# Will this change to a Trainium2 kernel pass its check?

The kernel runs 3 model parts in a row (fastc, vitl, phimoe) on the 8 cores of one Trainium2 chip. It is written with Tile and Bass and kept as a source tree under src/, which a build step joins into one file. The check builds it, runs it in the instruction-level simulator with the race detector on, and compares the outputs with a reference. The source before the change passes.

## The change

~~~diff
--- a/src/common/memory.py
+++ b/src/common/memory.py
@@ -113,6 +113,7 @@
     "ph_last_hid": (60928, "mlp", "mlp"),
     "ph_share": (12800, "mlp", "pattend"),
     "ph_shares": (22528, "mlp", "pattend"),
+    "vl_y10": (10240, "pattend", "leave"),
     "ph_xT": (15680, "pattend", "pattend"),
     "ph_c": (15936, "pattend", "pattend"),
     "ph_sq": (16448, "pattend", "pattend"),
@@ -135,10 +136,10 @@
     "ph_stats": (22144, "pattend", "pattend"),
     "ph_mix": (22176, "pattend", "leave"),
     "ph_mix_all": (26624, "pattend", "leave"),
-    "vl_y10": (10240, "leave", "leave"),
-    "vl_y11": (11264, "leave", "leave"),
-    "vl_y12": (11776, "leave", "leave"),
-    "vl_y13": (12032, "leave", "leave"),
+    "vl_y11": (10752, "leave", "leave"),
+    "vl_y12": (11264, "leave", "leave"),
+    "vl_y13": (11776, "leave", "leave"),
+    "vl_y14": (12032, "leave", "leave"),
     "ph_mixT": (13376, "leave", "leave"),
     "ph_y2": (14400, "leave", "leave"),
     "ph_y2_all": (27648, "leave", "leave"),
--- a/src/phimoe/attend.py
+++ b/src/phimoe/attend.py
@@ -18,7 +18,7 @@
     s_new = dve.did(nc.vector.tensor_tensor(h.s_new[:, :], ps, h.mask[:, :], ALU.add))
     dve.wait(pe.did(last))
     sT = dve.did(nc.vector.tensor_copy(out=h.sT[:, :, :], in_=by_key.rearrange("p t h b -> p t (h b)")))
-    own.down(2)
+    own.down(4)
     pe.wait(sT)
     for t in range(2):
         last = nc.tensor.transpose(m.arena.bank(6)[0:64, 256 + t * 128 : 384 + t * 128], h.sT[:, t, :], h.ident32[:, :])
@@ -46,7 +46,7 @@
     dve.wait(pe.did(nc.tensor.transpose(ps[0:OWN, 128:192], h.Pn[:, 256:272], m.const.ident[0:64, 0:64])))
     dve.did(nc.vector.tensor_copy(out=h.PT_new[:, :], in_=ps[0:OWN, 128:192]))
     t = dve.did(nc.vector.tensor_copy(out=h.PT[:, :, :].rearrange("p t c -> p (t c)"), in_=ps[:, 0:128]))
-    own.down(2)
+    own.down(4)
     out = m.arena.bank(6)[:, 0:64]
     cols, weights = out.rearrange("p (h b) -> p h b", b=OWN), h.PT[:, :, :].rearrange("p t (h b) -> p t h b", b=OWN)
     pe.wait(v_new, t)
@@ -61,7 +61,7 @@
         own.begin(done)
         qk, v_new = qkv(m, h, own, rows(m, h, own))
         Pn = softmax(m, h, *scores(m, h, own, qk, v_new))
-        own.down(9)
+        own.down(18)
         made = mix(m, h, own, Pn, v_new)
         done.at(m.pe.now(), m.const.ident, h.shares, h.avg, h.ones, h.diag, h.xT, h.sq, h.hT, h.wq, h.wk, h.wv, h.rot, h.raw, h.qk, h.keys, h.sT, h.ident32,
                 h.Pn, h.vT, h.v_new, h.PT, h.PT_new, h.values, m.arena.pairs[3])
--- a/src/phimoe/qkv.py
+++ b/src/phimoe/qkv.py
@@ -17,7 +17,7 @@
     raw = dve.did(nc.vector.tensor_copy(out=h.raw[:, :, :].rearrange("p h b -> p (h b)"), in_=raw_ps))
     act.wait(ready[1])
     vT = act.did(nc.scalar.copy(out=h.vT[:, :], in_=v_ps))
-    own.down(3)
+    own.down(6)
     turned = m.arena.bank(6)[:, 336 : 336 + 5 * OWN]
     pe.wait(raw)
     dve.wait(pe.did(nc.tensor.matmul(turned, lhsT=h.rot[:, :], rhs=h.raw[:, :, :], start=True, stop=True)))
@@ -26,6 +26,6 @@
     pe.wait(vT)
     act.wait(pe.did(nc.tensor.transpose(pv, h.vT[:, :], m.const.ident[:, :])))
     v_new = act.did(nc.scalar.copy(out=h.v_new[:, :], in_=pv))
-    own.down(2)
+    own.down(4)
     return qk, v_new
 
--- a/src/phimoe/rows.py
+++ b/src/phimoe/rows.py
@@ -32,7 +32,7 @@
     dve.wait(pool.did(nc.gpsimd.tensor_tensor(h.root[:, 1:2], h.root[:, 0:1], m.const.half[:, 0:1], ALU.pow)))
     diag = dve.did(nc.vector.tensor_scalar(h.diag[:, :], h.ident32[0:OWN, 0:OWN], h.root[0:OWN, 1:2], None, ALU.mult))
     own.up(1)
-    own.down(3)
+    own.down(6)
     roots = m.arena.bank(7)[:, 64 : 64 + OWN]
     pe.wait(diag)
     dve.wait(pe.did(nc.tensor.matmul(roots, lhsT=h.ones[:, :], rhs=h.diag[:, :], start=True, stop=True)))
@@ -40,6 +40,6 @@
     gain, bias = (h.cols.cols[:, 16 * j : 16 * j + 16].rearrange("p (c k) -> p c k", c=2).unsqueeze(3).to_broadcast(wide) for j in range(2))
     dve.wait(dve.did(nc.vector.tensor_tensor(h.scaled[:, :, :, :], h.cn[:, :, :].unsqueeze(1).to_broadcast(wide), gain, ALU.mult)))
     t = dve.did(nc.vector.tensor_tensor(h.hT[:, :, :, :], h.scaled[:, :, :, :], bias, ALU.add))
-    own.down(6)
+    own.down(12)
     return t
 
--- a/src/schedule.py
+++ b/src/schedule.py
@@ -81,16 +81,21 @@
         cols = slice(PIECES[i][0], PIECES[i][0] + PIECES[i][1])
         store(out=rows[:, 0, cols], in_=v.y1[i][:, :])
         store(out=rows[:, 1:8, cols], in_=h.y1_all[i][:, 1:8, :])
+    y1 = [(h.y1_all[i][:, :, :], v.y1[i][:, :]) for i in range(len(PIECES))]
+    with opened(m, [y1[0][0]], 1, "aside") as cc:
+        ph_attend.attend(m, h, own)
+        cc.gather(m, y1[0])
     with opened(m, [h.mix_all[:, :, :]], 1) as cc:
-        ph_attend.attend(m, h, own)
         cc.send(mix_to_all(h))
-    y1 = [(h.y1_all[i][:, :, :], v.y1[i][:, :]) for i in range(len(PIECES))]
-    with opened(m, [*(out for out, _ in y1), h.y2_all[:, :]], len(PIECES) + 1, "aside") as cc:
+    with opened(m, [*(out for out, _ in y1[1:]), h.y2_all[:, :]], len(PIECES), "aside") as cc:
         rest(m, v, own, 32 - own.k)
+        cc.gather(m, y1[1])
         collect(m, h)
-        rest(m, v, own, 96)
+        rest(m, v, own, 32)
+        cc.gather(m, y1[2])
+        rest(m, v, own, 64)
         leave(m, h)
-        cc.gather(m, *y1, (y2_of_all(h), h.y2[:, :]))
+        cc.gather(m, *y1[3:], (y2_of_all(h), h.y2[:, :]))
     for _ in on_core_0(m, SP):
         for i in range(len(PIECES)):
             y1_out(i)
--- a/src/vitl/config.py
+++ b/src/vitl/config.py
@@ -3,5 +3,5 @@
 OWN = 128
 EPS = 1e-5
 SLOPE = 1.702
-PIECES = ((0, 512, 4), (512, 256, 0), (768, 128, 2), (896, 128, 5))
+PIECES = ((0, 256, 4), (256, 256, 0), (512, 256, 2), (768, 128, 5), (896, 128, 4))
 
~~~

## Review

The change moves vl_y10 into the pattend scope, splits PIECES into five, doubles several own.down counts and opens the first gather around ph_attend.attend. Which order of steps does src/schedule.py set before phimoe?

~~~text
$ cat -n src/schedule.py | sed -n '1,80p'
1	from src.common.exchange import in_written_order, on_core_0, opened
2	from src.common.names import BF16, SP
3	from src.common.stream import Stream
4	from src.fastc import attend as fc_attend
5	from src.fastc.conv import conv
6	from src.fastc.config import EPS
7	from src.fastc.ffn import ffn, then_norm
8	from src.fastc.final import rows_plan, second_group, store_rows, then_out, to_next, turn_out
9	from src.fastc.qkv import queries_keys, to_heads, values, values_to_heads
10	from src.fastc.start import Meanwhile, load_small, other_diagonals, start
11	from src.fastc.state import Fastc
12	from src.phimoe import attend as ph_attend
13	from src.phimoe.leave import collect, leave, mix_to_all, y2_of_all
14	from src.phimoe.prepare import prepare, turn_keys
15	from src.phimoe.rows import shares_to_all
16	from src.phimoe.state import Phimoe
17	from src.vitl import attend as vl_attend
18	from src.vitl.config import PIECES
19	from src.vitl.enter import enter
20	from src.vitl.fold import Fold, fold_bias_now
21	from src.vitl.last import last_mlp
22	from src.vitl.mlp import Own, rest
23	from src.vitl.project import last_to_all, project, turn_bias
24	from src.vitl.state import Vitl
25	def fastc(m, f, v, h, stream):
26	    start(m, f, stream)
27	    ffn(m, f, f.xin, "f1", f.f1up, f.f1down, Meanwhile(m, f), then_norm(m, f, EPS), 3)
28	    with opened(m, [f.qT[0:64, :], f.kT[0:64, :]], 2) as cc:
29	        queries_keys(m, f)
30	        cc.send(*to_heads(f))
31	    with opened(m, [f.V[:, :, 0:64]], 3, "values") as cc:
32	        values(m, f)
33	        cc.send(*values_to_heads(f))
34	    other_diagonals(m, f)
35	    stream.start(3, 4, 5, 6, behind=(f.kT, f.V))
36	    with opened(m, [f.mix_got[0:84, :, :]], 1) as cc:
37	        fc_attend.attend(m, f)
38	        cc.send(fc_attend.to_owners(f))
39	    stream.start(8, 9, behind=(f.mix_got,))
40	    load_small(m, f, v, h)
41	    with opened(m, [c[:, :, :, :] for c in v.c_all], 2) as cc:
42	        conv(m, f)
43	        stream.start(10, 11)
44	        ffn(m, f, f.x, "f2", f.f2up, f.f2down, Fold(m, v), then_out(m, f), 5)
45	        turn_out(m, f, 0)
46	        cc.send(to_next(f, v, 0))
47	        second_group(m, f)
48	        fold_bias_now(m, v)
49	        turn_keys(m, h, (0, 1))
50	        turn_out(m, f, 1)
51	        cc.send(to_next(f, v, 1))
52	def vitl(m, f, v, h, stream, y0_all):
53	    turn_bias(m, v)
54	    enter(m, v)
55	    stream.start(12, behind=v.c_all)
56	    plan, outs = rows_plan(f, v, y0_all)
57	    with opened(m, outs, 2, "aside") as cc:
58	        cc.point_to_point(m, plan, outs)
59	    stream.start(7, 13, 14)
60	    v.load_late(m)
61	    with opened(m, [v.mix_got[:, :, :]], 1) as cc:
62	        vl_attend.attend(m, v)
63	        cc.send(vl_attend.to_owners(v))
64	    store_rows(m, f, y0_all)
65	    prepare(m, h)
66	    turn_keys(m, h, (2, 3))
67	    stream.start(16, behind=(v.mix_got,))
68	    own = Own(m, v)
69	    with opened(m, [h.last_got[:, :, :]], 1, "last") as cc:
70	        project(m, v, h)
71	        last_to_all(m, h, cc)
72	    with opened(m, [h.shares[:, :, :]], 1) as cc:
73	        last_mlp(m, v, h, own)
74	        cc.send(shares_to_all(h))
75	    stream.start(17, 15, 18, behind=(h.shares,))
76	    return own
77	def phimoe(m, v, h, own):
78	    store = m.nc.sync.dma_start
79	    rows = m.outs[1][:, :].rearrange("(r p) f -> p r f", p=128)
80	    def y1_out(i):
~~~

Lines 1 to 80 of src/schedule.py showed the steps before phimoe, the last exchange of shares closing at line 74. How do Own.up, Own.down and rest in src/vitl/mlp.py spend PIECES and their bank numbers?

~~~text
$ cat -n src/vitl/mlp.py | sed -n '1,80p'
1	from src.common.engines import Banks, section
2	from src.common.names import ACT, ALU
3	from src.common.norms import in_turn
4	from src.vitl.config import PIECES, SLOPE
5	class Own:
6	    def __init__(self, m, v):
7	        self.m, self.v, self.t, self.piece, self.k = m, v, 0, 0, 0
8	    def begin(self, done):
9	        self.done, self.banks, self.made, self.used = done, Banks(self.m, (0, 1, 2, 3)), {}, {}
10	    def end(self):
11	        for tick, tensor in self.used.values():
12	            self.done.at(tick, tensor)
13	    def use(self, tick, *tensors):
14	        for t in tensors:
15	            self.used[tick[0], id(t)] = tick, t
16	    def up(self, n):
17	        m, v, nc = self.m, self.v, self.m.nc
18	        for t in range(self.t, self.t + n):
19	            b, w = self.banks.take(), v.up[t // 8]
20	            ps = m.arena.bank(b)[:, 0:128]
21	            for i, k in enumerate(in_turn(8)):
22	                last = nc.tensor.matmul(ps, lhsT=w[:, k, t % 8 * 128 : t % 8 * 128 + 128], rhs=v.hT[:, k, :], start=i == 0, stop=i == 7)
23	            ready = m.pe.did(last)
24	            m.act.wait(ready)
25	            self.made[t] = m.act.did(nc.scalar.activation(out=v.hid[t // 8][:, t % 8, :], in_=ps, func=ACT.Silu, scale=SLOPE, bias=v.b_up[:, t : t + 1]))
26	            self.banks.give(b, self.made[t])
27	            self.use(ready, w, v.hT, m.arena.pairs[b // 2])
28	            self.use(self.made[t], v.hid[t // 8], v.b_up, m.arena.pairs[b // 2])
29	        self.t += n
30	    def down(self, n):
31	        m, v, nc = self.m, self.v, self.m.nc
32	        for i in range(n):
33	            (first, width, b), k = PIECES[self.piece], self.k
34	            ps, pair = m.arena.bank(b)[:, 0:width], m.arena.pairs[b // 2]
35	            m.pe.wait(self.made.get(k), None if k else self.banks.free.get(b))
36	            last = nc.tensor.matmul(ps, lhsT=v.hid[k // 8][:, k % 8, :], rhs=v.down[k // 8][:, k % 8, first : first + width], start=k == 0, stop=k == 31)
37	            self.k = (k + 1) % 32
38	            if k % 8 == 7 or i == n - 1:
39	                ready = m.pe.did(last)
40	                self.use(ready, v.hid[k // 8], v.down[k // 8], pair)
41	            if k == 31:
42	                m.dve.wait(ready)
43	                y1 = v.y1[self.piece]
44	                made = m.dve.did(nc.vector.scalar_tensor_tensor(y1[:, :], ps, 1 / SLOPE, v.xb[:, first : first + width], ALU.mult, ALU.add))
45	                self.use(made, y1, v.xb, pair)
46	                self.piece += 1
47	def rest(m, v, own, n):
48	    with section(m, "vl_rest") as done:
49	        own.begin(done)
50	        own.down(n)
51	        own.end()
~~~

The source names opened, in_written_order and on_core_0 as parts of src/common/exchange.py. How do opened, gather and send there allocate semaphores and wait?

~~~text
$ cat -n src/common/exchange.py | sed -n '1,80p'
1	from contextlib import contextmanager
2	from concourse import mybir
3	from concourse.replica_groups import get_cc_xor_peer_info
4	from src.common.names import EVERYONE
5	class Opened:
6	    def __init__(self, cc):
7	        self.cc, self.sems = cc, iter(cc.sems)
8	    def send(self, *moves):
9	        for out, src, kind, pattern, sizes in moves:
10	            sem = next(self.sems)
11	            inc = self.cc.remote_dma_broadcast_einops(out, src, remote_sem=sem, sizes=sizes, exact_deps=True, **{kind: pattern})
12	            self.cc.wait_inc(sem, inc, acquire=[out])
13	    def gather(self, m, *moves):
14	        sems = [next(self.sems) for _ in moves]
15	        for arm in m.tc.SwitchCoreId([mybir.EngineType.Pool], n=128):
16	            rank = arm.logical % 8
17	            if not rank:
18	                self.cc.wait_entry_barrier(synchronizes=[out for out, _ in moves])
19	            for sem, (out, src) in zip(sems, moves):
20	                if rank:
21	                    self.cc.remote_dma(out[:, rank, :], src, remote_sem=sem, **route(arm, 0))
22	                else:
23	                    inc = sum(route(arm, r)["dma_engine_mask"].bit_count() for r in range(1, 8))
24	                    self.cc.wait_inc(sem, inc, acquire=[out])
25	    def point_to_point(self, m, plan, outs):
26	        sems = [next(self.sems) for _ in outs]
27	        for arm in m.tc.SwitchCoreId([mybir.EngineType.Pool], n=128):
28	            rank = arm.logical % 8
29	            for to, n, out, src in plan[rank]:
30	                self.cc.remote_dma(out, src, remote_sem=sems[n], **route(arm, to))
31	            if not plan[rank]:
32	                self.cc.wait_entry_barrier(synchronizes=outs)
33	            for n, out in enumerate(outs):
34	                inc = sum(route(arm, r)["dma_engine_mask"].bit_count() for r in range(8) for to, k, *_ in plan[r] if (to, k) == (rank, n))
35	                if inc:
36	                    self.cc.wait_inc(sems[n], inc, acquire=[out])
37	    def from_core(self, m, rank, out, src):
38	        sem = next(self.sems)
39	        for arm in m.tc.SwitchCoreId([mybir.EngineType.Pool], n=128):
40	            if arm.logical % 8 == rank:
41	                for r in (0, 1, 2, 3, 4, 5, 6, 7):
42	                    self.cc.remote_dma(out, src, remote_sem=sem, **route(arm, r))
43	            else:
44	                self.cc.wait_entry_barrier(synchronizes=[out])
45	            self.cc.wait_inc(sem, route(arm, rank)["dma_engine_mask"].bit_count(), acquire=[out])
46	@contextmanager
47	def opened(m, outs, sends, stream=None):
48	    with m.tc.collective(replica_groups=EVERYONE, shared_outs=outs, sems=sends, stream=stream) as cc:
49	        yield Opened(cc)
50	def route(arm, rank):
51	    to = get_cc_xor_peer_info(arm.logical, arm.logical % 8 ^ rank)
52	    return dict(pid=to.peer_pid, routing_id=to.peer_routing_id, dma_engine_mask=to.peer_dma_mask)
53	def on_core_0(m, engine):
54	    for arm in m.tc.SwitchCoreId([engine], n=128):
55	        if arm.logical % 8 == 0:
56	            yield
57	def in_written_order(m):
58	    return m.tc.manual_schedule(engines={mybir.EngineType.Pool, mybir.EngineType.SP})
59	def to_all(out, src, pattern, **sizes):
60	    return out, src, "repeat", pattern, sizes or None
61	def swap(out, src, pattern, **sizes):
62	    return out, src, "rearrange", pattern, sizes or None
~~~

PIECES sets first, width and bank per piece in src/vitl/mlp.py lines 33 to 46; opened passes its sends count as sems, and gather takes one semaphore per move. Which entries in lines 60 to 139 of src/common/memory.py share bytes or scopes with vl_y10 to vl_y14?

~~~text
$ cat -n src/common/memory.py | sed -n '60,139p'
60	    "fc_u": (35456, "conv", "conv"),
61	    "vl_c_all0": (51200, "conv", "enter"),
62	    "vl_c_all1": (56320, "conv", "enter"),
63	    "vl_rows": (208896, "conv", "ffn2"),
64	    "vl_bv": (209984, "conv", "out"),
65	    "vl_gb16": (209408, "conv", "out"),
66	    "ph_rows": (210496, "conv", "keys"),
67	    "ph_flag": (209440, "conv", "mlp"),
68	    "vl_V": (13952, "ffn2", "vattend"),
69	    "vl_b_o": (25600, "ffn2", "project"),
70	    "fc_y00": (40960, "ffn2", "vattend"),
71	    "vl_qT": (43008, "ffn2", "vattend"),
72	    "vl_kT": (47104, "ffn2", "vattend"),
73	    "vl_cols": (209152, "ffn2", "project"),
74	    "vl_gain": (209920, "ffn2", "ffn2"),
75	    "vl_bv2": (210240, "ffn2", "enter"),
76	    "fc_cT0": (16064, "out", "enter"),
77	    "fc_cT1": (16704, "out", "enter"),
78	    "fc_y01": (41984, "out", "vattend"),
79	    "vl_bias": (209952, "out", "enter"),
80	    "vl_c": (2048, "enter", "enter"),
81	    "vl_rinv": (209536, "enter", "vattend"),
82	    "vl_up2": (12288, "enter", "enter"),
83	    "vl_b_up": (12544, "enter", "mlp"),
84	    "vl_PT0": (2048, "vattend", "vattend"),
85	    "vl_PT1": (6144, "vattend", "vattend"),
86	    "vl_mix_send": (18432, "vattend", "project"),
87	    "vl_mix_got": (20480, "vattend", "mlp"),
88	    "vl_xr": (24576, "enter", "project"),
89	    "vl_b_down": (35840, "vattend", "project"),
90	    "ph_cols": (210752, "keys", "pattend"),
91	    "ident32": (210944, "keys", "pattend"),
92	    "ph_mask": (211456, "keys", "pattend"),
93	    "ph_tiles16": (211520, "keys", "keys"),
94	    "ph_rot": (211648, "keys", "pattend"),
95	    "ph_avg": (14912, "keys", "pattend"),
96	    "ph_ones": (15168, "keys", "pattend"),
97	    "vl_mixT": (22528, "project", "project"),
98	    "vl_xb": (31744, "project", "leave"),
99	    "vl_n_stats": (37888, "project", "project"),
100	    "vl_n_mv": (27648, "project", "project"),
101	    "vl_n_rstd": (27680, "project", "project"),
102	    "vl_shift": (27712, "project", "project"),
103	    "vl_n_xn0": (38016, "project", "project"),
104	    "vl_hT": (40096, "project", "pattend"),
105	    "ph_last_send": (59392, "project", "mlp"),
106	    "ph_wq": (43008, "keys", "pattend"),
107	    "ph_last_got": (28672, "project", "mlp"),
108	    "vl_hid0": (2048, "mlp", "leave"),
109	    "vl_hid1": (4096, "mlp", "leave"),
110	    "vl_hid2": (6144, "mlp", "leave"),
111	    "vl_hid3": (8192, "mlp", "leave"),
112	    "ph_last_x": (59904, "mlp", "mlp"),
113	    "ph_last_hid": (60928, "mlp", "mlp"),
114	    "ph_share": (12800, "mlp", "pattend"),
115	    "ph_shares": (22528, "mlp", "pattend"),
116	    "ph_xT": (15680, "pattend", "pattend"),
117	    "ph_c": (15936, "pattend", "pattend"),
118	    "ph_sq": (16448, "pattend", "pattend"),
119	    "ph_diag": (16704, "pattend", "pattend"),
120	    "ph_root": (13312, "keys", "pattend"),
121	    "ph_cn": (16768, "pattend", "pattend"),
122	    "ph_scaled": (17280, "pattend", "pattend"),
123	    "ph_hT": (18304, "pattend", "pattend"),
124	    "ph_res": (18816, "pattend", "leave"),
125	    "ph_raw": (18944, "pattend", "pattend"),
126	    "ph_qk": (19104, "pattend", "pattend"),
127	    "ph_vT": (19264, "pattend", "pattend"),
128	    "ph_v_new": (19296, "pattend", "pattend"),
129	    "ph_sT": (19552, "pattend", "pattend"),
130	    "ph_s_new": (20064, "pattend", "pattend"),
131	    "ph_P": (20128, "pattend", "pattend"),
132	    "ph_Pn": (21216, "pattend", "pattend"),
133	    "ph_PT": (21760, "pattend", "pattend"),
134	    "ph_PT_new": (22016, "pattend", "pattend"),
135	    "ph_stats": (22144, "pattend", "pattend"),
136	    "ph_mix": (22176, "pattend", "leave"),
137	    "ph_mix_all": (26624, "pattend", "leave"),
138	    "vl_y10": (10240, "leave", "leave"),
139	    "vl_y11": (11264, "leave", "leave"),
~~~

In src/vitl/mlp.py line 35 a down waits on made and, at k zero, on banks.free. In src/phimoe/attend.py, which banks do scores, softmax and mix touch while the downs run?

~~~text
$ cat -n src/phimoe/attend.py | sed -n '1,75p'
1	from src.common.engines import section
2	from src.common.names import ACT, ALU, AXIS_X
3	from src.phimoe.config import OWN, SCALE
4	from src.phimoe.qkv import qkv
5	from src.phimoe.rows import rows
6	def scores(m, h, own, qk, v_new):
7	    nc, pe, dve = m.nc, m.pe, m.dve
8	    q = h.qk[:, 0:4, :]
9	    pe.wait(qk)
10	    ps = m.arena.bank(6)[0:64, 128 : 128 + OWN]
11	    new = pe.did(nc.tensor.matmul(ps, lhsT=q.rearrange("p h b -> p (h b)"), rhs=h.qk[:, 4, :], start=True, stop=True))
12	    pe.wait(v_new)
13	    by_key = m.arena.bank(7)[:, 128:256].rearrange("p (t h b) -> p t h b", t=2, b=OWN)
14	    for b in range(OWN):
15	        for t in range(2):
16	            last = nc.tensor.matmul(by_key[:, t, :, b], lhsT=h.keys[:, b, t, :], rhs=q[:, :, b], start=True, stop=True)
17	    dve.wait(new)
18	    s_new = dve.did(nc.vector.tensor_tensor(h.s_new[:, :], ps, h.mask[:, :], ALU.add))
19	    dve.wait(pe.did(last))
20	    sT = dve.did(nc.vector.tensor_copy(out=h.sT[:, :, :], in_=by_key.rearrange("p t h b -> p t (h b)")))
21	    own.down(2)
22	    pe.wait(sT)
23	    for t in range(2):
24	        last = nc.tensor.transpose(m.arena.bank(6)[0:64, 256 + t * 128 : 384 + t * 128], h.sT[:, t, :], h.ident32[:, :])
25	    return pe.did(last), s_new
26	def softmax(m, h, rows, s_new):
27	    nc, act, dve, st = m.nc, m.act, m.dve, h.stats
28	    past = m.arena.bank(6)[0:64, 256:512]
29	    dve.wait(s_new)
30	    dve.did(nc.vector.tensor_reduce(out=st[:, 1:2], in_=h.s_new[:, :], axis=AXIS_X, op=ALU.max))
31	    dve.wait(rows)
32	    dve.wait(dve.did(nc.vector.tensor_reduce(out=st[:, 0:1], in_=past, axis=AXIS_X, op=ALU.max)))
33	    act.wait(dve.did(nc.vector.tensor_scalar(st[:, 2:3], st[:, 0:1], st[:, 1:2], -SCALE, ALU.max, ALU.mult)))
34	    act.did(nc.scalar.activation(out=h.P[:, 0:256], in_=past, func=ACT.Exp, scale=SCALE, bias=st[:, 2:3], accum_out=st[:, 3:4]))
35	    t = act.did(nc.scalar.activation(out=h.P[:, 256:272], in_=h.s_new[:, :], func=ACT.Exp, scale=SCALE, bias=st[:, 2:3], accum_out=st[:, 4:5]))
36	    dve.wait(t)
37	    dve.wait(dve.did(nc.vector.tensor_tensor(st[:, 5:6], st[:, 3:4], st[:, 4:5], ALU.add)))
38	    dve.wait(dve.did(nc.vector.reciprocal(st[:, 6:7], st[:, 5:6])))
39	    return dve.did(nc.vector.tensor_scalar(h.Pn[:, :], h.P[:, :], st[:, 6:7], None, ALU.mult))
40	def mix(m, h, own, Pn, v_new):
41	    nc, pe, act, dve = m.nc, m.pe, m.act, m.dve
42	    ps = m.arena.bank16(7)[:, 512:704]
43	    pe.wait(Pn, v_new)
44	    for t in range(2):
45	        nc.tensor.transpose(ps[:, t * 64 : t * 64 + 64], h.Pn[:, t * 128 : t * 128 + 128], m.const.ident[0:64, 0:64])
46	    dve.wait(pe.did(nc.tensor.transpose(ps[0:OWN, 128:192], h.Pn[:, 256:272], m.const.ident[0:64, 0:64])))
47	    dve.did(nc.vector.tensor_copy(out=h.PT_new[:, :], in_=ps[0:OWN, 128:192]))
48	    t = dve.did(nc.vector.tensor_copy(out=h.PT[:, :, :].rearrange("p t c -> p (t c)"), in_=ps[:, 0:128]))
49	    own.down(2)
50	    out = m.arena.bank(6)[:, 0:64]
51	    cols, weights = out.rearrange("p (h b) -> p h b", b=OWN), h.PT[:, :, :].rearrange("p t (h b) -> p t h b", b=OWN)
52	    pe.wait(v_new, t)
53	    nc.tensor.matmul(out, lhsT=h.v_new[:, :], rhs=h.PT_new[:, :], start=True, stop=False)
54	    for b in range(OWN):
55	        for t in range(2):
56	            last = nc.tensor.matmul(cols[:, :, b], lhsT=h.values[:, b, t, :], rhs=weights[:, t, :, b], start=False, stop=b == OWN - 1 and t == 1)
57	    dve.wait(pe.did(last))
58	    return dve.did(nc.vector.tensor_copy(out=h.mix[:, :], in_=out))
59	def attend(m, h, own):
60	    with section(m, "ph_attend") as done:
61	        own.begin(done)
62	        qk, v_new = qkv(m, h, own, rows(m, h, own))
63	        Pn = softmax(m, h, *scores(m, h, own, qk, v_new))
64	        own.down(9)
65	        made = mix(m, h, own, Pn, v_new)
66	        done.at(m.pe.now(), m.const.ident, h.shares, h.avg, h.ones, h.diag, h.xT, h.sq, h.hT, h.wq, h.wk, h.wv, h.rot, h.raw, h.qk, h.keys, h.sT, h.ident32,
67	                h.Pn, h.vT, h.v_new, h.PT, h.PT_new, h.values, m.arena.pairs[3])
68	        done.at(made, h.xT, h.c, h.sq, h.res, h.root, h.diag, h.ident32, h.cn, h.cols.cols, h.scaled, h.hT, h.raw, h.qk, h.sT, h.s_new, h.mask, h.stats,
69	                h.P, h.Pn, h.PT, h.PT_new, h.mix, m.arena.pairs[3])
70	        done.act = [h.vT, h.v_new, h.P, h.s_new, h.stats, m.const.half, m.arena.pairs[3]]
71	        done.pool = [h.root, m.const.half]
72	        own.end()
~~~

The schedule lines of the diff fix attend inside one opened block before the change and rest in the next one. How does src/phimoe/rows.py order its up and down counts and which banks does it use?

~~~text
$ cat -n src/phimoe/rows.py | sed -n '1,50p'
1	from src.common.exchange import to_all
2	from src.common.names import ALU
3	from src.phimoe.config import EPS, OWN, ROWS
4	def shares_to_all(h):
5	    return to_all(h.shares[:, :, :], h.share[:, :], "R p f -> S p R f")
6	def rows(m, h, own):
7	    nc, pe, dve, pool = m.nc, m.pe, m.dve, m.pool
8	    half, wide, one = m.pid_dve & 1, [128, 2, 8, OWN], [128, 8, OWN]
9	    y1 = m.arena.bank(6)[:, 0:256]
10	    for r in range(8):
11	        last = nc.tensor.matmul(y1, lhsT=m.const.ident[:, :], rhs=h.shares[:, r, :], start=r == 0, stop=r == 7)
12	    y1 = y1.rearrange("p (k t) -> p k t", t=ROWS)
13	    dve.wait(pe.did(last))
14	    t = dve.did(nc.vector.tensor_copy(out=h.xT[:, :, :], in_=y1[:, :, m.ds(half * OWN, OWN)]))
15	    own.up(1)
16	    mean = m.arena.bank(7)[:, 0:OWN]
17	    pe.wait(t)
18	    for k in range(8):
19	        last = nc.tensor.matmul(mean, lhsT=h.avg[:, :], rhs=h.xT[:, k, :], start=k == 0, stop=k == 7)
20	    dve.wait(pe.did(last))
21	    by_row = lambda x: x.unsqueeze(1).to_broadcast(one)
22	    dve.wait(dve.did(nc.vector.tensor_tensor(h.c[:, :, :], h.xT[:, :, :], by_row(mean), ALU.subtract)))
23	    squares = dve.did(nc.vector.tensor_tensor(h.sq[:, :, :], h.c[:, :, :], h.c[:, :, :], ALU.mult))
24	    dve.did(nc.vector.tensor_copy(out=h.res[:, :, :], in_=y1[:, m.ds((m.pid_dve & 3) * 2, 2), :]))
25	    own.up(2)
26	    var = m.arena.bank(7)[0:OWN, 32:33]
27	    pe.wait(squares)
28	    for k in range(8):
29	        last = nc.tensor.matmul(var, lhsT=h.sq[:, k, :], rhs=h.avg[:, 0:1], start=k == 0, stop=k == 7)
30	    dve.wait(pe.did(last))
31	    pool.wait(dve.did(nc.vector.tensor_scalar(h.root[0:OWN, 0:1], var, EPS, None, ALU.add)))
32	    dve.wait(pool.did(nc.gpsimd.tensor_tensor(h.root[:, 1:2], h.root[:, 0:1], m.const.half[:, 0:1], ALU.pow)))
33	    diag = dve.did(nc.vector.tensor_scalar(h.diag[:, :], h.ident32[0:OWN, 0:OWN], h.root[0:OWN, 1:2], None, ALU.mult))
34	    own.up(1)
35	    own.down(3)
36	    roots = m.arena.bank(7)[:, 64 : 64 + OWN]
37	    pe.wait(diag)
38	    dve.wait(pe.did(nc.tensor.matmul(roots, lhsT=h.ones[:, :], rhs=h.diag[:, :], start=True, stop=True)))
39	    dve.wait(dve.did(nc.vector.tensor_tensor(h.cn[:, :, :], h.c[:, :, :], by_row(roots), ALU.mult)))
40	    gain, bias = (h.cols.cols[:, 16 * j : 16 * j + 16].rearrange("p (c k) -> p c k", c=2).unsqueeze(3).to_broadcast(wide) for j in range(2))
41	    dve.wait(dve.did(nc.vector.tensor_tensor(h.scaled[:, :, :, :], h.cn[:, :, :].unsqueeze(1).to_broadcast(wide), gain, ALU.mult)))
42	    t = dve.did(nc.vector.tensor_tensor(h.hT[:, :, :, :], h.scaled[:, :, :, :], bias, ALU.add))
43	    own.down(6)
44	    return t
~~~

Ups in rows.py sum to 1, 2 and 1 at lines 15, 25 and 34. The own.down calls sum to 54 in the changed attend, and made is emptied by begin at mlp.py line 9. How many up steps does last_mlp in src/vitl/last.py take, and does it begin or end own there?

~~~text
$ cat -n src/vitl/last.py | sed -n '1,50p'
1	from src.common.engines import section
2	from src.common.names import ACT, ALU
3	from src.phimoe.config import LAST, ROWS
4	from src.vitl.config import SLOPE
5	def last_mlp(m, v, h, own):
6	    nc, pe, act, dve, rows = m.nc, m.pe, m.act, m.dve, slice(LAST, LAST + ROWS)
7	    with section(m, "vl_last") as done:
8	        own.begin(done)
9	        own.up(12)
10	        ps = [m.arena.bank(6)[:, ROWS * j : ROWS * j + ROWS] for j in range(4)]
11	        for j in range(4):
12	            for k in range(8):
13	                last = nc.tensor.matmul(ps[j], lhsT=v.up[0][:, k, 128 * j : 128 * j + 128], rhs=h.last_got[:, k, :], start=k == 0, stop=k == 7)
14	        act.wait(pe.did(last))
15	        for j in range(4):
16	            hid = act.did(nc.scalar.activation(out=h.last_hid[:, j, :], in_=ps[j], func=ACT.Silu, scale=SLOPE, bias=v.b_up[:, j : j + 1]))
17	        done.at(pe.now(), h.last_got, v.up[0])
18	        x = m.arena.bank(7)[:, 0:256]
19	        for k in range(8):
20	            last = nc.tensor.transpose(x[:, ROWS * k : ROWS * k + ROWS], v.xb[rows, 128 * k : 128 * k + 128], h.ident32[rows, rows])
21	        dve.wait(pe.did(last))
22	        kept = dve.did(nc.vector.tensor_scalar(h.last_x[:, :], x, h.flag[:, 0:1], None, ALU.mult))
23	        own.up(1)
24	        pe.wait(hid)
25	        share = m.arena.bank(6)[:, 128:384]
26	        for k in range(8):
27	            for j in range(4):
28	                last = nc.tensor.matmul(share[:, ROWS * k : ROWS * k + ROWS], lhsT=v.down[0][:, j, 128 * k : 128 * k + 128], rhs=h.last_hid[:, j, :], start=j == 0, stop=j == 3)
29	        dve.wait(pe.did(last), kept)
30	        made = dve.did(nc.vector.scalar_tensor_tensor(h.share[:, :], share, 1 / SLOPE, h.last_x[:, :], ALU.mult, ALU.add))
31	        done.at(pe.now(), v.xb, h.ident32, v.down[0], h.last_hid, m.arena.pairs[3])
32	        done.at(hid, h.last_hid, v.b_up, m.arena.pairs[3])
33	        done.at(made, h.last_x, h.flag, h.share, m.arena.pairs[3])
34	        own.up(15)
35	        own.end()
~~~

last_mlp takes 12, 1 and 15 ups, so attend starts at 28 and its four ups take banks 0 to 3 in turn. src/common/exchange.py line 18 has core 0 alone call wait_entry_barrier with the outs of one gather. Where in lib/concourse/tile.py are wait_entry_barrier, the slots of a stream and the ready signal made?

~~~text
$ grep -rnE 'def wait_entry_barrier|def _entry_barrier_wait_once|def remote_dma|def collective|collective_wait_slots|def _refuse|stream is|alternate_barrier_sems|barrier_waited|def _token|alloc_collective' lib/concourse/tile.py
(library or docs, not printed)
~~~

The text of tile.py above line 645 may state the stream rules: what do lines 575 to 645 say of ready signals and slots reused by a later collective?

~~~text
$ cat -n lib/concourse/tile.py | sed -n '570,645p'
(library or docs, not printed)
~~~

Lines 602 to 632 of tile.py say that slots come from one ring, and that a ready signal waits for the arrivals announced by then on its slots and on those of the previous collective with its token, settled ones excepted, and on trn2 also on some older slots that a wait_inc has named in between. May wait_entry_barrier at line 1200 be called several times in one collective?

~~~text
$ cat -n lib/concourse/tile.py | sed -n '1200,1262p'
(library or docs, not printed)
~~~

The grep gave line 1416 for _entry_barrier_wait_once and 1404 to 1411 for the waits noted over arms. Does a second arm in a new block wait again on the same barrier value, or is it refused?

~~~text
$ cat -n lib/concourse/tile.py | sed -n '1376,1440p'
(library or docs, not printed)
~~~

Slots are taken in turn from a ring, so one more collective shifts them; src/ gives the counts. How many slots does that ring have?

~~~text
$ grep -rnE 'collective_(semaphore|sem|ring)|ring of collective|_RING|ring_size|CollectiveSemaphoreHandle\(|num_slots|slots_taken|_Taking\(' lib/concourse/tile.py
(library or docs, not printed)
~~~

The grep gave a default of eight slots; lines 1200 to 1209 and 1416 to 1429 let a new arm repeat the barrier wait. How Tile resets section counters and prices overlaps was not read. Does the changed kernel pass?

## Verdict

1. Change: attend runs 6+12+6+4+4+4+18 = 54 downs, so piece 0 ends in scores (32) and piece 1 stops at k=22. rest(10), rest(32), rest(64) finish pieces 1 to 4. Piece 0 is gathered before mix is sent.
2. Bank 0: last_mlp's ups are 12+1+15 = 28; attend's four take banks 0 to 3. At k=0, mlp.py line 35 waits for bank 0's activation. Attend and rows otherwise use banks 6 and 7; piece 4 reuses bank 4 in a later section with pairs[2] in both done tables.
3. hid: made covers k=28 to 31, and the ups precede rows' first down.
4. vl_y10: 10240 to 10752 follows vl_hid3's end (8192+2048); no entry live in pattend in lines 60 to 139 of memory.py overlaps it. The pieces end at 12288, below vl_b_up at 12544.
5. Slots: ring of 8. Earlier calls take 2+3+1+2+2+1+1+1 = 13, so the new ones take 5, then 6, then 7,0,1,2,3: disjoint. The ready signal of the last aside collective waits for piece 0's arrivals, whose sends stand earlier on Pool; no cycle.
6. Repeated gathers: the barrier wait may repeat per block. Heaviest, partly open: section counters and overlap in Tile; likely sound.

Forecast: passes.

## The check

~~~text
tile_stack_fastc_vitl_phimoe.py: 39 modules, 1999 lines
Relative error of output 0 in the simulator: 3.701e-03
Relative error of output 1 in the simulator: 4.550e-03
Relative error of output 2 in the simulator: 5.668e-03
1 passed
~~~

## What the pass rests on

The changed kernel passed with all three errors below six thousandths. Piece 1 starts at k zero in attend while DVE reads piece 0, and the two lie in banks 0 and 4. Does src/vitl/config.py hold the five pieces on one line?

~~~text
$ grep -rnE 'PIECES =' src/vitl/config.py
6:PIECES = ((0, 256, 4), (256, 256, 0), (512, 256, 2), (768, 128, 5), (896, 128, 4))
~~~

Does lib/concourse/race_detector.pyi mention PSUM accesses?

~~~text
$ grep -rnE '[Pp][Ss][Uu][Mm]|accum|RaceCondition|class ' lib/concourse/race_detector.pyi
(library or docs, not printed)
~~~

The doubled downs in src/phimoe/attend.py lie between waits of PE, and a PE wait on a later DVE tick would order piece 1. Which pe.wait and own.down lines does the changed file hold between scores and mix?

~~~text
$ grep -rnE 'pe\.wait|own\.down|dve\.did|Pn = softmax' src/phimoe/attend.py
9:    pe.wait(qk)
12:    pe.wait(v_new)
18:    s_new = dve.did(nc.vector.tensor_tensor(h.s_new[:, :], ps, h.mask[:, :], ALU.add))
20:    sT = dve.did(nc.vector.tensor_copy(out=h.sT[:, :, :], in_=by_key.rearrange("p t h b -> p t (h b)")))
21:    own.down(4)
22:    pe.wait(sT)
30:    dve.did(nc.vector.tensor_reduce(out=st[:, 1:2], in_=h.s_new[:, :], axis=AXIS_X, op=ALU.max))
32:    dve.wait(dve.did(nc.vector.tensor_reduce(out=st[:, 0:1], in_=past, axis=AXIS_X, op=ALU.max)))
33:    act.wait(dve.did(nc.vector.tensor_scalar(st[:, 2:3], st[:, 0:1], st[:, 1:2], -SCALE, ALU.max, ALU.mult)))
37:    dve.wait(dve.did(nc.vector.tensor_tensor(st[:, 5:6], st[:, 3:4], st[:, 4:5], ALU.add)))
38:    dve.wait(dve.did(nc.vector.reciprocal(st[:, 6:7], st[:, 5:6])))
39:    return dve.did(nc.vector.tensor_scalar(h.Pn[:, :], h.P[:, :], st[:, 6:7], None, ALU.mult))
43:    pe.wait(Pn, v_new)
47:    dve.did(nc.vector.tensor_copy(out=h.PT_new[:, :], in_=ps[0:OWN, 128:192]))
48:    t = dve.did(nc.vector.tensor_copy(out=h.PT[:, :, :].rearrange("p t c -> p (t c)"), in_=ps[:, 0:128]))
49:    own.down(4)
52:    pe.wait(v_new, t)
58:    return dve.did(nc.vector.tensor_copy(out=h.mix[:, :], in_=out))
63:        Pn = softmax(m, h, *scores(m, h, own, qk, v_new))
64:        own.down(18)
~~~

attend.py shows PE waiting on sT at line 22, before DVE reads out piece 0, and next on Pn at line 43, behind own.down(18) at line 64; the stub has PsumBankConflict as a RaceCondition. Does piece 1 in bank 4 still pass?

Piece 1 starts in own.down(18) of attend, right after piece 0 ended in scores, and PE has no wait there on the DVE instruction that turns bank 4 into y1[0]: sT at line 22 is an earlier DVE tick, Pn at line 43 comes after the downs. banks.free knows banks 0 to 3. Bank 0 for piece 1 is what keeps the two apart. With piece 1 in bank 4, its first matmuls overwrite the 256 columns that DVE reads with no order between them, so the race detector should stop the run.

~~~diff
--- a/src/vitl/config.py
+++ b/src/vitl/config.py
@@ -3,5 +3,5 @@
 OWN = 128
 EPS = 1e-5
 SLOPE = 1.702
-PIECES = ((0, 256, 4), (256, 256, 0), (512, 256, 2), (768, 128, 5), (896, 128, 4))
+PIECES = ((0, 256, 4), (256, 256, 4), (512, 256, 2), (768, 128, 5), (896, 128, 4))
 
~~~

data race: the build likely succeeds and the simulator should raise a RaceCondition or its PsumBankConflict on banks45, between PE's matmul of piece 1 at mlp.py line 36 and DVE's scalar_tensor_tensor at line 44.

~~~text
tile_stack_fastc_vitl_phimoe.py: 39 modules, 1999 lines
E   concourse.bass_interp.WorkerRaceCondition: Worker process crashed during simulation: 1 (exit code 1), 2 (exit code 1), 3 (exit code 1), 4 (exit code 1), 5 (exit code 1), 6 (exit code 1), 7 (exit code 1), 8 (exit code 1)
E   Worker 1 raised bass_rust.PsumBankConflict: PSUM bank conflict (core 0): PE WRITE(banks45) and the earlier DVE READ(banks45) both use PSUM bank 4, partitions 0-31, and nothing orders them: the earlier instruction is DVE instruction #297 and engine PE is only synchronized with DVE instructions through #296. Two engines may not access one 2048-byte PSUM bank within the same 32-partition quadrant at the same time, reads included and whether or not their bytes overlap (here partitions 0-127 on DVE and 0-127 on PE): the bank is one single-ported RAM per partition and the hardware does not arbitrate. On trn2 the NEFF runs to completion and NRT reports TRAINIUM_NC_ERROR_TYPE_PSUM_COLLISION (NRT_EXEC_COMPLETED_WITH_ERR, code 1004), a colliding read can return corrupted data and a colliding Activation or DVE write is mostly dropped; measured for every pairing of a PE write, an Activation read or write and a DVE read or write in one block, clean across quadrants and across banks. Order the two with a semaphore wait, or put them on different banks. (neuron-cc's scheduler fences such pairs, 
E   Prior Instruction I-4854 : DVE TensorScalarPtr wait:S[did_pe]>=322 out=[dt.bfloat16@timed_kernel/vl_y10_202_set:[[256, 128], [1, 256]]] in=[dt.float32@banks45_set:[[1024, 128], [1, 256]], 0.5875440658049353, dt.float32@timed_kernel/vl_xb_191_set:[[1024, 128], [1, 256]]] op0=AluOpType.mult reverse0=False op1=AluOpType.add reverse1=False apply_transpose=False is_tensor_scalar_addr=False is_scalar_tensor_tensor=True is_tensor_tensor_scan=False negate_second_output=False  update:S[did_dve]++1 layer=timed_kernel
E   Current Instruction I-4873 :  PE Matmult out=[dt.float32@banks45_set:[[1024, 128], [1, 256]]] in=[dt.bfloat16@timed_kernel/vl_down0_215_set+256:[[8192, 128], [1, 256]], dt.bfloat16@timed_kernel/vl_hid0_198_set:[[1024, 128], [1, 128]]] start_tensor_calc=True stop_tensor_calc=False tile_size=(128, 128) tile_position=(0, 0)  layer=timed_kernel
E   Prior READ AP: PhysicalAccessPattern(ap=[[1024, 128], [1, 256]], offset=0, dtype=dt.float32, dynamic_ap_info=None, memref='banks45', memsetref='banks45_set', shape_register=None, bass_ap=None)
E   Current WRITE AP: PhysicalAccessPattern(ap=[[1024, 128], [1, 256]], offset=0, dtype=dt.float32, dynamic_ap_info=None, memref='banks45', memsetref='banks45_set', shape_register=None, bass_ap=None)
E   Prior Instruction Traceback:
E     File "test_sim_stack_fastc_vitl_phimoe.py", line 1161, in test_tile_stack_fastc_vitl_phimoe
E       _rtest()
E     File "test_sim_stack_fastc_vitl_phimoe.py", line 867, in test_tile_stack_fastc_vitl_phimoe
E       _ret = tile_stack_fastc_vitl_phimoe_kernel(tc, ins, outs)
E     File "src/main.py:12, in tile_stack_fastc_vitl_phimoe_kernel
E       schedule__run(common_machine__Machine(tc, ins, outs))
E     File "src/schedule.py:111, in schedule__run
E       schedule__phimoe(m, v, h, schedule__vitl(m, f, v, h, stream, y0_all))
E     File "src/schedule.py:86, in schedule__phimoe
E       phimoe_attend__attend(m, h, own)
E     File "src/phimoe/attend.py:63, in phimoe_attend__attend
E       Pn = phimoe_attend__softmax(m, h, *phimoe_attend__scores(m, h, own, qk, v_new))
E     File "src/phimoe/attend.py:21, in phimoe_attend__scores
E       own.down(4)
E     File "src/vitl/mlp.py:44, in down
E       made = m.dve.did(nc.vector.scalar_tensor_tensor(y1[:, :], ps, 1 / vitl_config__SLOPE, v.xb[:, first : first + width], common_names__ALU.mult, common_names__ALU.add))
E   Current Instruction Traceback:
E     File "test_sim_stack_fastc_vitl_phimoe.py", line 1161, in test_tile_stack_fastc_vitl_phimoe
E       _rtest()
E     File "test_sim_stack_fastc_vitl_phimoe.py", line 867, in test_tile_stack_fastc_vitl_phimoe
E       _ret = tile_stack_fastc_vitl_phimoe_kernel(tc, ins, outs)
E     File "src/main.py:12, in tile_stack_fastc_vitl_phimoe_kernel
E       schedule__run(common_machine__Machine(tc, ins, outs))
E     File "src/schedule.py:111, in schedule__run
E       schedule__phimoe(m, v, h, schedule__vitl(m, f, v, h, stream, y0_all))
E     File "src/schedule.py:86, in schedule__phimoe
E       phimoe_attend__attend(m, h, own)
E     File "src/phimoe/attend.py:64, in phimoe_attend__attend
E       own.down(18)
E     File "src/vitl/mlp.py:36, in down
E       last = nc.tensor.matmul(ps, lhsT=v.hid[k // 8][:, k % 8, :], rhs=v.down[k // 8][:, k % 8, first : first + width], start=k == 0, stop=k == 31)
E   (The other workers' errors are in this exception's `raised`, and on stderr.)
1 failed
~~~

## Why

In src/vitl/config.py the changed PIECES puts piece 0 in bank 4 and piece 1 in bank 0. In src/phimoe/attend.py, own.down(4) in scores ends piece 0, DVE turns its bank into vl_y10, and own.down(18) starts piece 1 before PE waits for Pn at line 43. The changed kernel passed; with piece 1 moved to bank 4 and nothing else altered, core 0 raised PsumBankConflict: PE was synchronized with DVE through #296, while the read was #297. The runs do not isolate the place of vl_y10 or the earlier gather. In these runs and in the source before, consecutive pieces in different banks held, while two consecutive pieces in one bank failed where no order stood between DVE's read and PE's next write.

Read before the verdict: src/schedule.py:1-80, src/vitl/mlp.py:1-80, src/common/exchange.py:1-80, src/common/memory.py:60-139, src/phimoe/attend.py:1-75, src/phimoe/rows.py:1-50, src/vitl/last.py:1-50, lib/concourse/tile.py:570-645, lib/concourse/tile.py:1200-1262, lib/concourse/tile.py:1376-1440.
